# Will this change to a Trainium2 kernel pass its check?

The kernel runs 3 model parts in a row (siglip, confl, internlm) on the 8 cores of one Trainium2 chip. It is written with Tile and Bass and kept as a source tree under src/, which a build step joins into one file. The check builds it, runs it in the instruction-level simulator with the race detector on, and compares the outputs with a reference. The source before the change passes.

## The change

~~~diff
--- a/src/common/attention.py
+++ b/src/common/attention.py
@@ -1,5 +1,4 @@
 from concourse import mybir
-from src.common.warm import warm
 ALU = mybir.AluOpType
 ACT = mybir.ActivationFunctionType
 AX = mybir.AxisListType
@@ -58,14 +57,14 @@
 def out(nc, a, s, n, i, mix, bias, dh, rows):
     nc.vector.wait_ge(s.at_v, n + max(i, 3) + 1)
     nc.vector.tensor_scalar(mix(i % 2, i // 4), region(a, i, dh, rows), bias(i % 2), None, ALU.add).then_inc(s.at_x, 1)
-def run(nc, a, s, n, q, k, v, mix, bias, dh, rows, idle, between):
+def run(nc, a, s, n, q, k, v, mix, bias, dh, rows, fill, between):
     score(nc, a, s, n, 0, q, k)
     peak(nc, a, s, n, 0)
     power(nc, a, s, n, 0)
     for i in (1, 2):
         score(nc, a, s, n, i, q, k)
         peak(nc, a, s, n, i)
-    warm(nc, a, idle, PV[0][0])
+    fill()
     for i in range(COMBOS + 2):
         if i + 1 < COMBOS:
             power(nc, a, s, n, i + 1)
--- a/src/confl/attn.py
+++ b/src/confl/attn.py
@@ -1,9 +1,9 @@
 from src.common import attention, mlp, own
+from src.common.warm import warm
 from src.confl import chain, plan
 from src.confl.config import D, DH, W
 def run(nc, a, s, stream, n, outs, pieces, k0):
     nc.tensor.wait_ge(s.rot_dve, 7)
-    nc.tensor.wait_ge(s.rot_act, 4)
     rows = lambda hd: slice(64 * hd, 64 * hd + 64)
     q = lambda hd, t: a["qT"][:, hd, t * 128 : t * 128 + 128]
     k = lambda hd: a["kT"][:, 0, :]
@@ -12,7 +12,8 @@
     out = lambda h: project(nc, a, s, stream, h, outs, tuple(x + 2 * h * y for x, y in zip(pieces, (2, 1, 1))))
     half0 = out(0)
     rest = lambda: nc.tensor.wait_ge(s.rot_dve, 8)
-    attention.run(nc, a, s, n, q, k, v, mix, lambda hd: 0.0, DH, 64, 5, {0: [rest], 8: half0[0:2], 9: half0[2:4]})
+    fill = lambda: (warm(nc, a, 5, attention.PV[0][0]), nc.tensor.wait_ge(s.rot_act, 4))
+    attention.run(nc, a, s, n, q, k, v, mix, lambda hd: 0.0, DH, 64, fill, {0: [rest], 8: half0[0:2], 9: half0[2:4]})
     mlp.down(out(1), {})
     for h in range(2):
         own.seed(nc, a, s, h, k0, W)
--- a/src/confl/qkv.py
+++ b/src/confl/qkv.py
@@ -5,7 +5,7 @@
 from src.confl.config import K, SCALE
 ALU = mybir.AluOpType
 ACT = mybir.ActivationFunctionType
-ACC, SWAP, VT = (0, 1, 4), (7, 2), 3
+ACC, SWAP, VT = (0, 1, 4), (7, 2), (3, 5)
 ORDER = ((0, 1), (1, 0))
 SWAPPED = (3, 5)
 def project(nc, a, s, stream, h, arrived, vec):
@@ -36,10 +36,10 @@
     swap(first)
     part(2, 4)
     swap(second)
-    mlp.free(nc, s, VT)
+    mlp.free(nc, s, VT[h])
     t.wait_ge(s.rot_act, 2 * h + 1)
     for u in range(2):
-        x = t.transpose(a.b16(VT, 256)[:, u * 128 : u * 128 + 128], a["vraw"][:, h, u * 128 : u * 128 + 128], a["ident"][:, :])
+        x = t.transpose(a.b16(VT[h], 256)[:, u * 128 : u * 128 + 128], a["vraw"][:, h, u * 128 : u * 128 + 128], a["ident"][:, :])
     x.then_inc(s.rot_pe, 1)
 def clear(nc, a, s):
     nc.vector.wait_ge(s.at_s, 8)
@@ -60,5 +60,5 @@
             v.tensor_tensor(dst[0:64, 0, cols], raw[0:64, cols], t1[0:64, :], ALU.add)
             v.tensor_tensor(dst[64:128, 1, cols], raw[64:128, cols], t1[64:128, :], ALU.add).then_inc(s.rot_dve, 1)
     nc.scalar.wait_ge(s.rot_pe, 6 * h + 6)
-    nc.scalar.copy(a["V"][:, 2 * h : 2 * h + 2, 0:128], a.b16(VT, 256).rearrange("p (u e) -> p u e", u=2)).then_inc(s.rot_act, 1)
+    nc.scalar.copy(a["V"][:, 2 * h : 2 * h + 2, 0:128], a.b16(VT[h], 256).rearrange("p (u e) -> p u e", u=2)).then_inc(s.rot_act, 1)
 
--- a/src/siglip/attn.py
+++ b/src/siglip/attn.py
@@ -1,15 +1,22 @@
 from src.common import attention, mlp
-from src.siglip import chain, plan
+from src.siglip import chain, plan, qkv
 from src.siglip.config import D, DH
 def run(nc, a, s, stream):
     q = lambda hd, t: a["qT"][:, hd, t * 128 : t * 128 + 128]
     k = lambda hd: a["kT"][:, hd, :]
     v = lambda c, hd: a["V"][:, c, hd * DH : hd * DH + DH]
     mix = lambda hd, h: a["mixT"][0:DH, hd, h * 256 : h * 256 + 256]
-    for sem in (s.qk_dve, s.qk_act, s.v_act, s.v_dve):
+    for sem in (s.qk_dve, s.qk_act):
         nc.tensor.wait_ge(sem, 2)
+    def fill():
+        qkv.keys(nc, a, s, 1, (0, 1))
+        qkv.keep_q(nc, a, s, 1)
+        qkv.values(nc, a, s)
+    def rest():
+        for sem, n in ((s.qk_dve, 4), (s.v_act, 2), (s.v_dve, 2)):
+            nc.tensor.wait_ge(sem, n)
     half0 = project(nc, a, s, stream, 0)
-    attention.run(nc, a, s, 0, q, k, v, mix, lambda hd: a["qkvb"][0:DH, 4 + hd : 5 + hd], DH, 0, 5, {8: half0[0:3], 9: half0[3:6]})
+    attention.run(nc, a, s, 0, q, k, v, mix, lambda hd: a["qkvb"][0:DH, 4 + hd : 5 + hd], DH, 0, fill, {0: [rest], 8: half0[0:3], 9: half0[3:6]})
     mlp.down(project(nc, a, s, stream, 1), {})
     chain.loaded(nc, s, stream)
     chain.collect(nc, a, s, 0)
--- a/src/siglip/qkv.py
+++ b/src/siglip/qkv.py
@@ -6,6 +6,7 @@
 ALU = mybir.AluOpType
 ACT = mybir.ActivationFunctionType
 BANKS = (4, 7, 5, 6)
+V = (2, 6)
 def clear(nc, a, s):
     for n in ("sw_o", "qT", "kT", "mixT"):
         x = nc.gpsimd.memset(a[n][64:128, :, :], 0.0)
@@ -33,32 +34,35 @@
 def biases(nc, a, s, cols):
     nc.vector.wait_ge(s.fold_pe, 1)
     nc.vector.tensor_tensor(a["qkvb"][0:DH, :], a.f32(FOLD, 6)[0:DH, :], cols[0:DH, 0:6], ALU.add).then_inc(s.fold_dve, 1)
-def keys(nc, a, s, h):
+def keys(nc, a, s, h, parts):
     t, hall, w = nc.tensor, a[f"hall{h}"], a["sg_qkv"]
     t.wait_ge(s.gat[h], ARRIVE)
-    for g in range(4):
+    for g in parts:
         i, hd = g // 2, g % 2
         t.wait_ge(*((s.fold_w, 1), (s.fold_k, 1))[i])
         if g == 3 and h == 0:
             t.wait_ge(s.own_dve[1], 2)
+        if h and not i:
+            t.wait_ge(s.qk_dve, hd + 1)
         ps = a.f32(BANKS[g])[0:DH, h * 256 : h * 256 + 256]
         for c in range(K):
             x = t.matmul(ps, w[:, i, c, hd * DH : hd * DH + DH], tokens.half(hall, c), start=c == 0, stop=c == K - 1, skip_group_check=True)
         x.then_inc(s.qk_pe, 1)
-def keep(nc, a, s):
+def keep_q(nc, a, s, h):
+    nc.vector.wait_ge(s.zero, 2)
     nc.vector.wait_ge(s.fold_dve, 1)
-    for eng in (nc.vector, nc.scalar, nc.tensor):
-        eng.wait_ge(s.zero, 2)
-    for g in range(4):
-        i, hd = g // 2, g % 2
-        ps, b = a.f32(BANKS[g])[0:DH, :], a["qkvb"][0:DH, g : g + 1]
-        if i:
-            nc.scalar.wait_ge(s.fold_dve, 1)
-            nc.scalar.wait_ge(s.qk_pe, 5 + g)
-            nc.scalar.activation(a["kT"][0:DH, hd, :], ps, ACT.Identity, bias=b).then_inc(s.qk_act, 1)
-        else:
-            nc.vector.wait_ge(s.qk_pe, 5 + g)
-            nc.vector.tensor_scalar(a["qT"][0:DH, hd, :], ps, b, SCALE, ALU.add, ALU.mult).then_inc(s.qk_dve, 1)
+    cols = slice(h * 256, h * 256 + 256)
+    for hd in range(HEADS):
+        nc.vector.wait_ge(s.qk_pe, 6 * h + hd + 1)
+        ps, b = a.f32(BANKS[hd])[0:DH, cols], a["qkvb"][0:DH, hd : hd + 1]
+        nc.vector.tensor_scalar(a["qT"][0:DH, hd, cols], ps, b, SCALE, ALU.add, ALU.mult).then_inc(s.qk_dve, 1)
+def keep_k(nc, a, s):
+    nc.scalar.wait_ge(s.zero, 2)
+    nc.scalar.wait_ge(s.fold_dve, 1)
+    for hd in range(HEADS):
+        nc.scalar.wait_ge(s.qk_pe, 5 + hd)
+        ps, b = a.f32(BANKS[2 + hd])[0:DH, :], a["qkvb"][0:DH, 2 + hd : 3 + hd]
+        nc.scalar.activation(a["kT"][0:DH, hd, :], ps, ACT.Identity, bias=b).then_inc(s.qk_act, 1)
 def order(nc, a, s, h):
     eng, sem = ((nc.scalar, s.h1_act), (nc.vector, s.h1_dve))[h]
     out = a["h1"][:, :, h * 256 : h * 256 + 256].rearrange("p c (u r i) -> p c u r i", u=2, r=8)
@@ -68,10 +72,12 @@
 def values(nc, a, s):
     t, h1, w = nc.tensor, a["h1"], a["sg_qkv"]
     t.wait_ge(s.fold_w, 2)
-    t.wait_ge(s.fold_dve, 1)
+    t.wait_ge(s.qk_act, 2)
     for u in range(4):
-        ps = a.f32((u + 2) % 4, QKV)
+        ps = a.f32(V[u % 2], QKV)
         u % 2 or t.wait_ge(s.h1_dve if u else s.h1_act, 1)
+        if u > 1:
+            t.wait_ge((s.v_act, s.v_dve)[u % 2], 1)
         for c in range(K):
             x = t.matmul(ps, h1[:, c, u * 128 : u * 128 + 128], w[:, 2, c, :], start=c == 0, stop=c == K - 1)
         x.then_inc(s.v_pe, 1)
--- a/src/siglip/start.py
+++ b/src/siglip/start.py
@@ -18,10 +18,11 @@
     qkv.scale(nc, a, s, stream, 2)
     entry.residual(nc, a)
     qkv.biases(nc, a, s, cols)
-    for h in range(2):
-        qkv.keys(nc, a, s, h)
-        qkv.order(nc, a, s, h)
-        h or small()
-    qkv.keep(nc, a, s)
-    qkv.values(nc, a, s)
+    qkv.keys(nc, a, s, 0, range(4))
+    qkv.order(nc, a, s, 0)
+    small()
+    qkv.keep_q(nc, a, s, 0)
+    qkv.keys(nc, a, s, 1, (2, 3))
+    qkv.keep_k(nc, a, s)
+    qkv.order(nc, a, s, 1)
 
~~~

## Review

The diff splits VT in src/confl/qkv.py into banks 3 and 5, while SWAPPED there also names (3, 5), and it moves the rot_act wait in src/confl/attn.py. Which lines of src/confl/qkv.py use SWAPPED, VT, rot_pe, rot_act and rot_dve, and in what engine order do they stand?

~~~text
$ cat -n src/confl/qkv.py | sed -n '1,64p'
1	from concourse import mybir
2	from src.common import mlp, tokens
3	from src.common.exchange import ARRIVE
4	from src.confl import plan
5	from src.confl.config import K, SCALE
6	ALU = mybir.AluOpType
7	ACT = mybir.ActivationFunctionType
8	ACC, SWAP, VT = (0, 1, 4), (7, 2), 3
9	ORDER = ((0, 1), (1, 0))
10	SWAPPED = (3, 5)
11	def project(nc, a, s, stream, h, arrived, vec):
12	    t, v, hall, w = nc.tensor, nc.vector, a[f"hall{h}"], a["cw_qkv"]
13	    cols = slice(h * 256, h * 256 + 256)
14	    def part(i, n):
15	        t.wait_ge(*stream.at(plan.WQ + i))
16	        if h:
17	            t.wait_ge(*((s.rot_dve, 1), (s.rot_dve, 2), (s.rot_act, 1))[i])
18	        for c in range(K):
19	            x = t.matmul(a.f32(ACC[i], 256), w[:, i, c, :], tokens.half(hall, c), start=c == 0, stop=c == K - 1)
20	        x.then_inc(s.rot_pe, 1)
21	        if i < 2:
22	            v.wait_ge(s.rot_pe, 6 * h + n)
23	            raw = a["qraw"] if i == 0 else a["kraw"]
24	            v.tensor_scalar(raw[:, cols], a.f32(ACC[i], 256), vec("b_k" if i else "b_q"), 1.0 if i else SCALE, ALU.add, ALU.mult).then_inc(s.rot_dve, 1)
25	        else:
26	            nc.scalar.wait_ge(s.rot_pe, 6 * h + n)
27	            nc.scalar.activation(a["vraw"][:, h, :], a.f32(ACC[2], 256), ACT.Identity, bias=vec("b_v")).then_inc(s.rot_act, 1)
28	    def swap(i):
29	        mlp.free(nc, s, SWAP[i])
30	        t.wait_ge(s.rot_dve, 4 * h + (ORDER[h].index(i) + 1))
31	        t.matmul(a.f32(SWAP[i], 256), a["swap"][:, :], (a["qraw"], a["kraw"])[i][:, cols], start=True, stop=True).then_inc(s.rot_pe, 1)
32	    t.wait_ge(s.gat[h], ARRIVE * arrived)
33	    first, second = ORDER[h]
34	    part(first, 1)
35	    part(second, 2)
36	    swap(first)
37	    part(2, 4)
38	    swap(second)
39	    mlp.free(nc, s, VT)
40	    t.wait_ge(s.rot_act, 2 * h + 1)
41	    for u in range(2):
42	        x = t.transpose(a.b16(VT, 256)[:, u * 128 : u * 128 + 128], a["vraw"][:, h, u * 128 : u * 128 + 128], a["ident"][:, :])
43	    x.then_inc(s.rot_pe, 1)
44	def clear(nc, a, s):
45	    nc.vector.wait_ge(s.at_s, 8)
46	    nc.vector.memset(a["qT"][64:128, 0, :], 0.0)
47	    nc.vector.memset(a["qT"][0:64, 1, :], 0.0)
48	def rotate(nc, a, s, h):
49	    v, cols = nc.vector, slice(h * 256, h * 256 + 256)
50	    for n, i in enumerate(ORDER[h]):
51	        raw, dst = ((a["qraw"], a["qT"]), (a["kraw"], a["kT"]))[i]
52	        t1 = a["rt"][:, i, :]
53	        v.wait_ge(s.rot_pe, 6 * h + SWAPPED[n])
54	        v.tensor_tensor(t1, a.f32(SWAP[i], 256), a["sinT"][:, cols], ALU.mult)
55	        v.tensor_tensor(raw[:, cols], raw[:, cols], a["cosT"][:, cols], ALU.mult)
56	        v.drain()
57	        if i:
58	            v.tensor_tensor(dst[:, 0, cols], raw[:, cols], t1, ALU.add).then_inc(s.rot_dve, 1)
59	        else:
60	            v.tensor_tensor(dst[0:64, 0, cols], raw[0:64, cols], t1[0:64, :], ALU.add)
61	            v.tensor_tensor(dst[64:128, 1, cols], raw[64:128, cols], t1[64:128, :], ALU.add).then_inc(s.rot_dve, 1)
62	    nc.scalar.wait_ge(s.rot_pe, 6 * h + 6)
63	    nc.scalar.copy(a["V"][:, 2 * h : 2 * h + 2, 0:128], a.b16(VT, 256).rearrange("p (u e) -> p u e", u=2)).then_inc(s.rot_act, 1)
~~~

src/confl/qkv.py shows the transpose of half h waiting for mlp.free on the bank and for rot_act 2h+1, and the copy into V waiting for rot_pe 6h+6. The diff passes fill into attention.run in src/common/attention.py. Which PSUM banks do scores, transposed weights and PV use there, and which semaphores guard them before and after the fill place?

~~~text
$ cat -n src/common/attention.py | sed -n '1,80p'
1	from concourse import mybir
2	from src.common.warm import warm
3	ALU = mybir.AluOpType
4	ACT = mybir.ActivationFunctionType
5	AX = mybir.AxisListType
6	COMBOS = 8
7	SCORES = (0, 1, 3)
8	PV = ((2, 2), (4, 7))
9	def score(nc, a, s, n, i, q, k):
10	    if n + i > 2:
11	        nc.tensor.wait_ge(s.at_e, n + i - 2)
12	    nc.tensor.matmul(a.f32(SCORES[i % 3]), q(i % 2, i // 2), k(i % 2), start=True, stop=True).then_inc(s.at_s, 1)
13	def peak(nc, a, s, n, i):
14	    nc.vector.wait_ge(s.at_s, n + i + 1)
15	    nc.vector.tensor_reduce(a["sm"][:, i % 4, 0:1], a.f32(SCORES[i % 3]), AX.X, ALU.max, negate=True).then_inc(s.at_m, 1)
16	def power(nc, a, s, n, i):
17	    sm = a["sm"][:, i % 4, :]
18	    nc.scalar.wait_ge(s.at_m, n + i + 1)
19	    if n + i > 2:
20	        nc.scalar.wait_ge(s.at_t, n + i - 2)
21	    nc.scalar.activation(a["P"][:, i % 3, :], a.f32(SCORES[i % 3]), ACT.Exp, bias=sm[:, 0:1], accum_out=sm[:, 1:2]).then_inc(s.at_e, 1)
22	def scale(nc, a, s, n, i):
23	    sm, last = a["sm"][:, i % 4, :], i == COMBOS - 1
24	    nc.vector.wait_ge(s.at_e, n + i + 1)
25	    nc.vector.reciprocal(sm[:, 2:3], sm[:, 1:2]).then_inc(s.at_r, 1)
26	    eng = nc.vector if last else nc.gpsimd
27	    if last:
28	        eng.drain()
29	        eng.wait_ge(s.at_p, n + i)
30	    else:
31	        eng.wait_ge(s.at_r, n + i + 1)
32	    if n + i > 2:
33	        eng.wait_ge(s.at_t, n + i - 2)
34	    eng.tensor_scalar(a["inverse"][:, i % 3, :], a["ident"][:, :], sm[:, 2:3], None, ALU.mult).then_inc(s.at_p, 1)
35	def turn(nc, a, s, n, i):
36	    t, P, ps = nc.tensor, a["P"][:, i % 3, :], a.f32(5 + i % 2)
37	    t.wait_ge(s.at_p, n + i + 1)
38	    if n + i > 1:
39	        t.wait_ge(s.at_c, n + i - 1)
40	    for c in range(4):
41	        x = t.matmul(ps[:, c * 128 : c * 128 + 128], P[:, c * 128 : c * 128 + 128], a["inverse"][:, i % 3, :], start=True, stop=True, skip_group_check=True)
42	    x.then_inc(s.at_t, 1)
43	def keep(nc, a, s, n, i):
44	    nc.scalar.wait_ge(s.at_t, n + i + 1)
45	    if n + i > 1:
46	        nc.scalar.wait_ge(s.at_v, n + i - 1)
47	    nc.scalar.copy(a["PT"][:, i % 2, :], a.f32(5 + i % 2)).then_inc(s.at_c, 1)
48	def region(a, i, dh, rows):
49	    lo, col = rows * (i % 2), 0 if rows or i // 4 else 256 * (i % 2)
50	    return a.bank[PV[i // 4][i % 2]][lo : lo + dh, col : col + 256]
51	def weigh(nc, a, s, n, i, v, dh, rows):
52	    nc.tensor.wait_ge(s.at_c, n + i + 1)
53	    c0 = (i // 2 % 2) * 128
54	    po = region(a, i, dh, rows)[:, c0 : c0 + 128]
55	    for c in range(4):
56	        x = nc.tensor.matmul(po, v(c, i % 2), a["PT"][:, i % 2, c * 128 : c * 128 + 128], start=c == 0, stop=c == 3, skip_group_check=True)
57	    x.then_inc(s.at_v, 1)
58	def out(nc, a, s, n, i, mix, bias, dh, rows):
59	    nc.vector.wait_ge(s.at_v, n + max(i, 3) + 1)
60	    nc.vector.tensor_scalar(mix(i % 2, i // 4), region(a, i, dh, rows), bias(i % 2), None, ALU.add).then_inc(s.at_x, 1)
61	def run(nc, a, s, n, q, k, v, mix, bias, dh, rows, idle, between):
62	    score(nc, a, s, n, 0, q, k)
63	    peak(nc, a, s, n, 0)
64	    power(nc, a, s, n, 0)
65	    for i in (1, 2):
66	        score(nc, a, s, n, i, q, k)
67	        peak(nc, a, s, n, i)
68	    warm(nc, a, idle, PV[0][0])
69	    for i in range(COMBOS + 2):
70	        if i + 1 < COMBOS:
71	            power(nc, a, s, n, i + 1)
72	        if i < COMBOS:
73	            scale(nc, a, s, n, i)
74	        if i == 6:
75	            for j in (2, 3):
76	                out(nc, a, s, n, j, mix, bias, dh, rows)
77	        if i + 3 < COMBOS:
78	            score(nc, a, s, n, i + 3, q, k)
79	            peak(nc, a, s, n, i + 3)
80	        if 0 < i <= COMBOS:
~~~

The first read of src/confl/qkv.py did not show what mlp.free waits for, nor who calls project, rotate and the siglip functions that the diff renames. Where in src/ are mlp.free and warm defined, and where are they, keep, keys, values, attention.run, rotate and project called?

~~~text
$ grep -rnE 'def free|mlp\.free|qkv\.|warm\(|attention\.run|FREE|def warm|\.VT|attention\.[A-Z]' src
src/schedule.py:31:    warm(nc, a, 5, 4)
src/schedule.py:35:    warm(nc, a, 4, 4)
src/schedule.py:38:    warm(nc, a, 7, 4)
src/schedule.py:43:    cqkv.clear(nc, a, s)
src/schedule.py:49:    warm(nc, a, 3, 4)
src/schedule.py:66:    cqkv.project(nc, a, s, stream, 0, 4, C1)
src/schedule.py:68:    cqkv.rotate(nc, a, s, 0)
src/schedule.py:69:    warm(nc, a, 4, 5)
src/schedule.py:70:    cqkv.project(nc, a, s, stream, 1, 4, C1)
src/schedule.py:72:    cqkv.rotate(nc, a, s, 1)
src/schedule.py:86:        mlp.free(nc, s, b)
src/schedule.py:87:    warm(nc, a, 5, 2)
src/schedule.py:89:    warm(nc, a, 4, 2)
src/schedule.py:94:    iqkv.angles(nc, a)
src/schedule.py:111:    warm(nc, a, 5, 2)
src/schedule.py:115:        iqkv.fold(nc, a, s, stream, C(f"ilm_g{t}"), t)
src/schedule.py:136:    warm(nc, a, 20, 0)
src/schedule.py:140:    iqkv.project(nc, a, s, 7)
src/schedule.py:141:    iqkv.rotate(nc, a, s)
src/internlm/mix.py:42:    warm(nc, a, 10, 1)
src/internlm/keys.py:10:        mlp.free(nc, s, banks[i])
src/common/warm.py:1:def warm(nc, a, n, bank):
src/common/mlp.py:22:def free(nc, s, bank):
src/common/attention.py:68:    warm(nc, a, idle, PV[0][0])
src/confl/attn.py:15:    attention.run(nc, a, s, n, q, k, v, mix, lambda hd: 0.0, DH, 64, 5, {0: [rest], 8: half0[0:2], 9: half0[2:4]})
src/confl/qkv.py:29:        mlp.free(nc, s, SWAP[i])
src/confl/qkv.py:39:    mlp.free(nc, s, VT)
src/siglip/start.py:12:    qkv.clear(nc, a, s)
src/siglip/start.py:13:    qkv.scale_k(nc, a, s, stream)
src/siglip/start.py:15:        qkv.fold(nc, a, s, stream, part)
src/siglip/start.py:16:    qkv.scale(nc, a, s, stream, 0)
src/siglip/start.py:18:    qkv.scale(nc, a, s, stream, 2)
src/siglip/start.py:20:    qkv.biases(nc, a, s, cols)
src/siglip/start.py:22:        qkv.keys(nc, a, s, h)
src/siglip/start.py:23:        qkv.order(nc, a, s, h)
src/siglip/start.py:25:    qkv.keep(nc, a, s)
src/siglip/start.py:26:    qkv.values(nc, a, s)
src/siglip/attn.py:12:    attention.run(nc, a, s, 0, q, k, v, mix, lambda hd: a["qkvb"][0:DH, 4 + hd : 5 + hd], DH, 0, 5, {8: half0[0:3], 9: half0[3:6]})
~~~

src/common/attention.py puts scores in banks 0, 1, 3, transposed weights in 5 and 6, PV in 2, 2, 4, 7, with fill after three scores; only confl/attn.py and siglip/attn.py call attention.run. For siglip, which banks do fold, keys and values hold, and which engines increment zero, fold_dve, fold_w, qk_dve, v_act and v_dve in src/siglip/qkv.py?

~~~text
$ cat -n src/siglip/qkv.py | sed -n '1,80p'
1	from concourse import mybir
2	from src.common import tokens
3	from src.common.exchange import ARRIVE
4	from src.siglip import plan
5	from src.siglip.config import DH, HEADS, K, QKV, SCALE
6	ALU = mybir.AluOpType
7	ACT = mybir.ActivationFunctionType
8	BANKS = (4, 7, 5, 6)
9	def clear(nc, a, s):
10	    for n in ("sw_o", "qT", "kT", "mixT"):
11	        x = nc.gpsimd.memset(a[n][64:128, :, :], 0.0)
12	        n in ("sw_o", "mixT") and x.then_inc(s.zero, 1)
13	FOLD = 3
14	def fold(nc, a, s, stream, part):
15	    t, w, ps, bias = nc.tensor, a["sw_qkv"], a.f32(FOLD, 6), a["biasA"]
16	    t.wait_ge(s.col_dve, 1)
17	    t.wait_ge(*stream.at(plan.WQ + part))
18	    for hd in range(HEADS):
19	        out = ps[0:DH, 2 * part + hd : 2 * part + hd + 1]
20	        for c in range(K):
21	            x = t.matmul(out, w[:, part, c, hd * DH : hd * DH + DH], bias[:, c : c + 1], start=c == 0, stop=c == K - 1, skip_group_check=True)
22	    part == 2 and x.then_inc(s.fold_pe, 1)
23	def scale(nc, a, s, stream, i):
24	    nc.vector.wait_ge(*stream.at(plan.WQ + i))
25	    gain = a["gainA"][:, :].unsqueeze(2).broadcast_to([128, K, QKV])
26	    nc.vector.tensor_tensor(a["sg_qkv"][:, i, :, :], a["sw_qkv"][:, i, :, :], gain, ALU.mult).then_inc(s.fold_w, 1)
27	def scale_k(nc, a, s, stream):
28	    nc.scalar.wait_ge(s.col_dve, 1)
29	    nc.scalar.wait_ge(*stream.at(plan.WK))
30	    for c in range(K):
31	        x = nc.scalar.activation(a["sg_qkv"][:, 1, c, :], a["sw_qkv"][:, 1, c, :], ACT.Copy, scale=a["gainA"][:, c : c + 1])
32	    x.then_inc(s.fold_k, 1)
33	def biases(nc, a, s, cols):
34	    nc.vector.wait_ge(s.fold_pe, 1)
35	    nc.vector.tensor_tensor(a["qkvb"][0:DH, :], a.f32(FOLD, 6)[0:DH, :], cols[0:DH, 0:6], ALU.add).then_inc(s.fold_dve, 1)
36	def keys(nc, a, s, h):
37	    t, hall, w = nc.tensor, a[f"hall{h}"], a["sg_qkv"]
38	    t.wait_ge(s.gat[h], ARRIVE)
39	    for g in range(4):
40	        i, hd = g // 2, g % 2
41	        t.wait_ge(*((s.fold_w, 1), (s.fold_k, 1))[i])
42	        if g == 3 and h == 0:
43	            t.wait_ge(s.own_dve[1], 2)
44	        ps = a.f32(BANKS[g])[0:DH, h * 256 : h * 256 + 256]
45	        for c in range(K):
46	            x = t.matmul(ps, w[:, i, c, hd * DH : hd * DH + DH], tokens.half(hall, c), start=c == 0, stop=c == K - 1, skip_group_check=True)
47	        x.then_inc(s.qk_pe, 1)
48	def keep(nc, a, s):
49	    nc.vector.wait_ge(s.fold_dve, 1)
50	    for eng in (nc.vector, nc.scalar, nc.tensor):
51	        eng.wait_ge(s.zero, 2)
52	    for g in range(4):
53	        i, hd = g // 2, g % 2
54	        ps, b = a.f32(BANKS[g])[0:DH, :], a["qkvb"][0:DH, g : g + 1]
55	        if i:
56	            nc.scalar.wait_ge(s.fold_dve, 1)
57	            nc.scalar.wait_ge(s.qk_pe, 5 + g)
58	            nc.scalar.activation(a["kT"][0:DH, hd, :], ps, ACT.Identity, bias=b).then_inc(s.qk_act, 1)
59	        else:
60	            nc.vector.wait_ge(s.qk_pe, 5 + g)
61	            nc.vector.tensor_scalar(a["qT"][0:DH, hd, :], ps, b, SCALE, ALU.add, ALU.mult).then_inc(s.qk_dve, 1)
62	def order(nc, a, s, h):
63	    eng, sem = ((nc.scalar, s.h1_act), (nc.vector, s.h1_dve))[h]
64	    out = a["h1"][:, :, h * 256 : h * 256 + 256].rearrange("p c (u r i) -> p c u r i", u=2, r=8)
65	    src = a[f"hall{h}"][:, :, :].rearrange("p r (c u i) -> p c u r i", u=2, i=16)
66	    eng.wait_ge(s.gat[h], ARRIVE)
67	    (eng.tensor_copy if h else eng.copy)(out, src).then_inc(sem, 1)
68	def values(nc, a, s):
69	    t, h1, w = nc.tensor, a["h1"], a["sg_qkv"]
70	    t.wait_ge(s.fold_w, 2)
71	    t.wait_ge(s.fold_dve, 1)
72	    for u in range(4):
73	        ps = a.f32((u + 2) % 4, QKV)
74	        u % 2 or t.wait_ge(s.h1_dve if u else s.h1_act, 1)
75	        for c in range(K):
76	            x = t.matmul(ps, h1[:, c, u * 128 : u * 128 + 128], w[:, 2, c, :], start=c == 0, stop=c == K - 1)
77	        x.then_inc(s.v_pe, 1)
78	        eng, sem = ((nc.scalar, s.v_act), (nc.vector, s.v_dve))[u % 2]
79	        eng.wait_ge(s.v_pe, u + 1)
80	        (eng.tensor_copy if u % 2 else eng.copy)(a["V"][:, u, 0:QKV], ps).then_inc(sem, 1)
~~~

src/siglip/qkv.py shows FOLD in bank 3, keys in 4, 7, 5, 6, zero incremented by gpsimd after sw_o and mixT. The later reads of hall1, h1 and sg_qkv may outlive whatever frees that memory. Which other lines of src/ wait for qk_pe, qk_dve, qk_act, v_pe, v_act, v_dve, h1_act, h1_dve, rot_act, rot_pe, rot_dve and zero?

~~~text
$ grep -rnE '\bqk_(pe|dve|act)|\bv_(pe|act|dve)\b|h1_(act|dve)|rot_(act|pe|dve)|\.zero\b|"zero"|fold_(w|k|dve|pe)' src
src/common/sems.py:3:vec_in1 vec_in2 vec_in3 qk_pe qk_dve qk_act v_pe
src/common/sems.py:4:v_act v_dve res_pe h1_act h1_dve vec_in cst_dve vec_pe vec_dve rot_pe rot_dve
src/common/sems.py:5:rot_act tab_pe tab_dve norm_in row_in glu_pe glu_act glu_dve cv_pe cv_dve cv_tr
src/common/sems.py:6:cv_act sent sent0 norm_in2 y2_pe y2_act kt_pe kt_act il_pe il_dve il_act il_sq fold_dve il_fold
src/common/sems.py:7:fold_pe fold_w fold_k hand_pe y_dve""".split()
src/confl/attn.py:5:    nc.tensor.wait_ge(s.rot_dve, 7)
src/confl/attn.py:6:    nc.tensor.wait_ge(s.rot_act, 4)
src/confl/attn.py:14:    rest = lambda: nc.tensor.wait_ge(s.rot_dve, 8)
src/confl/qkv.py:17:            t.wait_ge(*((s.rot_dve, 1), (s.rot_dve, 2), (s.rot_act, 1))[i])
src/confl/qkv.py:20:        x.then_inc(s.rot_pe, 1)
src/confl/qkv.py:22:            v.wait_ge(s.rot_pe, 6 * h + n)
src/confl/qkv.py:24:            v.tensor_scalar(raw[:, cols], a.f32(ACC[i], 256), vec("b_k" if i else "b_q"), 1.0 if i else SCALE, ALU.add, ALU.mult).then_inc(s.rot_dve, 1)
src/confl/qkv.py:26:            nc.scalar.wait_ge(s.rot_pe, 6 * h + n)
src/confl/qkv.py:27:            nc.scalar.activation(a["vraw"][:, h, :], a.f32(ACC[2], 256), ACT.Identity, bias=vec("b_v")).then_inc(s.rot_act, 1)
src/confl/qkv.py:30:        t.wait_ge(s.rot_dve, 4 * h + (ORDER[h].index(i) + 1))
src/confl/qkv.py:31:        t.matmul(a.f32(SWAP[i], 256), a["swap"][:, :], (a["qraw"], a["kraw"])[i][:, cols], start=True, stop=True).then_inc(s.rot_pe, 1)
src/confl/qkv.py:40:    t.wait_ge(s.rot_act, 2 * h + 1)
src/confl/qkv.py:43:    x.then_inc(s.rot_pe, 1)
src/confl/qkv.py:53:        v.wait_ge(s.rot_pe, 6 * h + SWAPPED[n])
src/confl/qkv.py:58:            v.tensor_tensor(dst[:, 0, cols], raw[:, cols], t1, ALU.add).then_inc(s.rot_dve, 1)
src/confl/qkv.py:61:            v.tensor_tensor(dst[64:128, 1, cols], raw[64:128, cols], t1[64:128, :], ALU.add).then_inc(s.rot_dve, 1)
src/confl/qkv.py:62:    nc.scalar.wait_ge(s.rot_pe, 6 * h + 6)
src/confl/qkv.py:63:    nc.scalar.copy(a["V"][:, 2 * h : 2 * h + 2, 0:128], a.b16(VT, 256).rearrange("p (u e) -> p u e", u=2)).then_inc(s.rot_act, 1)
src/siglip/attn.py:9:    for sem in (s.qk_dve, s.qk_act, s.v_act, s.v_dve):
src/siglip/plan.py:28:    nc.sync.wait_ge(s.zero, 1)
src/siglip/qkv.py:12:        n in ("sw_o", "mixT") and x.then_inc(s.zero, 1)
src/siglip/qkv.py:22:    part == 2 and x.then_inc(s.fold_pe, 1)
src/siglip/qkv.py:26:    nc.vector.tensor_tensor(a["sg_qkv"][:, i, :, :], a["sw_qkv"][:, i, :, :], gain, ALU.mult).then_inc(s.fold_w, 1)
src/siglip/qkv.py:32:    x.then_inc(s.fold_k, 1)
src/siglip/qkv.py:34:    nc.vector.wait_ge(s.fold_pe, 1)
src/siglip/qkv.py:35:    nc.vector.tensor_tensor(a["qkvb"][0:DH, :], a.f32(FOLD, 6)[0:DH, :], cols[0:DH, 0:6], ALU.add).then_inc(s.fold_dve, 1)
src/siglip/qkv.py:41:        t.wait_ge(*((s.fold_w, 1), (s.fold_k, 1))[i])
src/siglip/qkv.py:47:        x.then_inc(s.qk_pe, 1)
src/siglip/qkv.py:49:    nc.vector.wait_ge(s.fold_dve, 1)
src/siglip/qkv.py:51:        eng.wait_ge(s.zero, 2)
src/siglip/qkv.py:56:            nc.scalar.wait_ge(s.fold_dve, 1)
src/siglip/qkv.py:57:            nc.scalar.wait_ge(s.qk_pe, 5 + g)
src/siglip/qkv.py:58:            nc.scalar.activation(a["kT"][0:DH, hd, :], ps, ACT.Identity, bias=b).then_inc(s.qk_act, 1)
src/siglip/qkv.py:60:            nc.vector.wait_ge(s.qk_pe, 5 + g)
src/siglip/qkv.py:61:            nc.vector.tensor_scalar(a["qT"][0:DH, hd, :], ps, b, SCALE, ALU.add, ALU.mult).then_inc(s.qk_dve, 1)
(47 lines in all)
~~~

No grep line outside src/confl and src/siglip waits for these counts; src/siglip/plan.py line 28 waits for zero 1, and 40 lines printed plus seven in src/siglip/qkv.py already read make the 47. The earlier grep named src/schedule.py lines 31 to 89. What stands around both attention calls there, and what writes banks 3 and 5?

~~~text
$ cat -n src/schedule.py | sed -n '18,92p'
18	ACT = mybir.ActivationFunctionType
19	BF = mybir.dt.bfloat16
20	def blocks(nc, a, s, stream, vs, vc, full):
21	    S, C = (lambda n: a["vecS"][:, vs.col[n] :]), (lambda n: a["vecC"][:, vc.col[n] :])
22	    C1 = lambda n: C(n)[:, 0:1]
23	    key = lambda c: keys.chunk(nc, a, s, stream, c, (4, 7))
24	    got = lambda h, k, factor, seeded=False: chain.collect(nc, a, s, h, k, factor, seeded)
25	    take = lambda h: chain.handover(nc, a, s, h, 1, 288)
26	    go = lambda h, k, n: chain.settle(nc, a, s, h, k, n)
27	    out = lambda h, k: own.launch(nc, a, s, h, k, 256)
28	    keep = lambda h, k: own.save(nc, a, s, h, k, 256)
29	    sattn.run(nc, a, s, stream)
30	    table(nc, a, ACT.Gelu_apprx_tanh, 0)
31	    warm(nc, a, 5, 4)
32	    schain.settle(nc, a, s, 0)
33	    own.launch(nc, a, s, 0, 0, 288)
34	    schain.collect(nc, a, s, 1)
35	    warm(nc, a, 4, 4)
36	    schain.settle(nc, a, s, 1)
37	    own.launch(nc, a, s, 1, 0, 288)
38	    warm(nc, a, 7, 4)
39	    up_bias = a["vecS"][:, vs.col["b_up"] : vs.col["b_up"] + 4], S("b_up_t")
40	    sff.up(nc, a, s, stream, 0, up_bias, {})
41	    tables.loaded(nc, s, stream)
42	    tables.expand(nc, a, s, stream, a["taps"])
43	    cqkv.clear(nc, a, s)
44	    sff.down(nc, a, s, stream, 0, {})
45	    sff.up(nc, a, s, stream, 1, up_bias, {3: lambda: take(0), 4: lambda: go(0, 1, 0)})
46	    sff.down(nc, a, s, stream, 1, {1: lambda: out(0, 1)})
47	    table(nc, a, ACT.Silu, 1)
48	    tables.turn(nc, a, s)
49	    warm(nc, a, 3, 4)
50	    up1 = lambda h, hooks: ff.up(nc, a, s, stream, h, "f1", 10 + 4 * h, 3, C("b_f1up"), cplan.F1UP, hooks)
51	    down1 = lambda h, hooks: ff.down(nc, a, s, stream, h, "f1", 10 + 4 * h, (24 + 4 * h, 20 + 4 * h, 4), cplan.F1DOWN, hooks)
52	    up1(0, {2: lambda: take(1), 3: lambda: go(1, 1, 0)})
53	    down1(0, {0: lambda: out(1, 1)})
54	    nc.tensor.wait_ge(s.tab_dve, 3)
55	    key(0)
56	    nc.tensor.wait_ge(s.up_act, 14)
57	    up1(1, {2: lambda: got(0, 2, 0.5), 3: lambda: go(0, 2, 1)})
58	    down1(1, {})
59	    nc.gpsimd.wait_ge(s.sct[1][1], ARRIVE * 3)
60	    out(0, 2)
61	    own.seed(nc, a, s, 1, 2, 256)
62	    key(1)
63	    got(1, 2, 0.5, True)
64	    go(1, 2, 1)
65	    nc.tensor.wait_ge(s.kt_act, 4)
66	    cqkv.project(nc, a, s, stream, 0, 4, C1)
67	    out(1, 2)
68	    cqkv.rotate(nc, a, s, 0)
69	    warm(nc, a, 4, 5)
70	    cqkv.project(nc, a, s, stream, 1, 4, C1)
71	    table(nc, a, ACT.Exp, 2)
72	    cqkv.rotate(nc, a, s, 1)
73	    keep(1, 2)
74	    outputs.send(nc, s, s.yout0, *((full[0], a[f"y0_{h}"][:, :], h) for h in range(2)))
75	    attn.run(nc, a, s, stream, 8, 4, (32, 28, 4), 3)
76	    table(nc, a, ACT.Sigmoid, 3)
77	    go(0, 3, 2)
78	    out(0, 3)
79	    key(2)
80	    keep(0, 3)
81	    got(1, 3, 1.0, True)
82	    go(1, 3, 2)
83	    out(1, 3)
84	    keep(1, 3)
85	    for b in range(4):
86	        mlp.free(nc, s, b)
87	    warm(nc, a, 5, 2)
88	    conv.glu(nc, a, s, stream, 0, 5, C1)
89	    warm(nc, a, 4, 2)
90	    conv.glu(nc, a, s, stream, 1, 5, C1)
91	    table(nc, a, ACT.Silu, 4)
92	    nc.tensor.wait_ge(s.kt_act, 6)
~~~

src/schedule.py shows project, rotate, warm into bank 5 at line 69, project of half 1, rotate, then attn.run, with no other matmul writer named between lines 70 and 75. The change now calls free for bank 5 at half 1. What does free in src/common/mlp.py wait for, and what state does it alter for later users of banks 3 and 5?

~~~text
$ cat -n src/common/mlp.py | sed -n '1,80p'
1	from concourse import mybir
2	from src.common import exchange, tokens
3	from src.common.exchange import ARRIVE
4	ACT = mybir.ActivationFunctionType
5	def up(nc, a, s, h, n, K, w, sizes, func, bias, arrived, loaded, hooks):
6	    t, hall, hid = nc.tensor, a[f"hall{h}"], a[f"hid{h}"]
7	    t.wait_ge(s.gat[h], ARRIVE * arrived)
8	    t.wait_ge(*loaded)
9	    for m, rows in enumerate(sizes):
10	        ps = a.f32((n + m) % 2, 256)
11	        free(nc, s, (n + m) % 2)
12	        if n + m > 1:
13	            t.wait_ge(s.up_act, n + m - 1)
14	        for c in range(K):
15	            i = t.matmul(ps[0:rows, :], w(c, m), tokens.half(hall, c), start=c == 0, stop=c == K - 1)
16	        i.then_inc(s.up_pe, 1)
17	        nc.scalar.wait_ge(s.up_pe, n + m + 1)
18	        nc.scalar.activation(hid[0:rows, m, :], ps[0:rows, :], func, bias=bias(m)[0:rows, 0:1]).then_inc(s.up_act, 1)
19	        hooks.get(m, lambda: None)()
20	def pieces(D):
21	    return [(u, lo, min(512, D - lo)) for u in range(2) for lo in range(0, D, 512)]
22	def free(nc, s, bank):
23	    if bank in s.pieces:
24	        nc.tensor.wait_ge(*s.pieces.pop(bank))
25	def steps(nc, a, s, h, n, D, lhs, sizes, w, ready, loaded, dve=(), later=None, banks=(2, 3)):
26	    t, part, count = nc.tensor, a[f"part{h}"], len(pieces(D)) // 2
27	    def copied(q):
28	        mine = sum(p in dve for p in range(q))
29	        return n[1] + q - mine, n[2] + mine
30	    def step(q, u, lo, cols):
31	        if q == 0:
32	            t.wait_ge(*loaded)
33	        bank = banks[(n[0] + q) % len(banks)]
34	        free(nc, s, bank)
35	        ps, on_dve = a.f32(bank, cols), q in dve
36	        s.pieces[bank] = (s.dn_dve, copied(q + 1)[1]) if on_dve else (s.dn_act, copied(q + 1)[0])
37	        for m, rows in enumerate(sizes):
38	            if q == 0 or (u == 1 and lo == 0):
39	                t.wait_ge(*ready[m] if q == 0 else ready[-1])
40	            i = t.matmul(ps, lhs(m, u), w[0:rows, m, lo : lo + cols], start=m == 0, stop=m == len(sizes) - 1)
41	        i.then_inc(s.dn_pe, 1)
42	        eng = nc.vector if on_dve else nc.scalar
43	        eng.wait_ge(s.dn_pe, n[0] + q + 1)
44	        out = part[:, u, lo : lo + cols]
45	        (eng.tensor_copy(out, ps) if on_dve else eng.copy(out, ps)).then_inc(s.dn_dve if on_dve else s.dn_act, 1)
46	        if q % count == count - 1:
47	            send = lambda: scatter(nc, a, s, h, u, D, copied(q + 1))
48	            send() if later is None else later.append(send)
49	    return [lambda q=q, p=p: step(q, *p) for q, p in enumerate(pieces(D))]
50	def down(todo, hooks):
51	    for q, step in enumerate(todo):
52	        step()
53	        hooks.get(q, lambda: None)()
54	def scatter(nc, a, s, h, u, D, copies):
55	    nc.gpsimd.wait_ge(s.dn_act, copies[0])
56	    nc.gpsimd.wait_ge(s.dn_dve, copies[1])
57	    exchange.scatter(nc, s, a[f"recv{h}"][:, u : u + 1, 0:D], a[f"part{h}"][:, u : u + 1, 0:D], s.sct[h][u])
~~~

src/common/mlp.py lines 22 to 24 show free popping a recorded copy wait for a bank from s.pieces. src/siglip/qkv.py line 43 waits for own_dve before bank 6, so another step likely uses that bank too. Which other lines of src/ name PSUM banks through a.f32, a.b16, a.bank or a banks tuple, and do any touch bank 5, 6 or 3 near these phases?

~~~text
$ grep -rnE 'a\.(f32|b16|bank)\b|banks ?=|BANKS? ?=|own_dve' src
src/prologue.py:24:    ps = a.f32(7, vs.w)
src/prologue.py:74:    ps = a.f32(7, vs.w)
src/prologue.py:79:        ps = a.f32((2, 4)[i], vec.w)
src/internlm/mix.py:6:BANKS = (7, 4)
src/internlm/mix.py:10:    nc.tensor.matmul(a.f32(6, 256), a["perm"][:, :], a["y1_1"][:, :], start=True, stop=True).then_inc(s.y2_pe, 1)
src/internlm/mix.py:12:    nc.scalar.copy(a["y2"][:, :], a.f32(6, 256)).then_inc(s.y2_act, 1)
src/internlm/mix.py:23:        ps, mine = a.f32(bank, 2 * n), slice(half * n, half * n + n)
src/internlm/mix.py:38:    t, ps = nc.tensor, a.f32(OUT, 256)
src/internlm/spread.py:6:BANK = 6
src/internlm/spread.py:13:    nc.tensor.wait_ge(s.own_dve[1], own_done)
src/internlm/spread.py:14:    nc.tensor.matmul(a.f32(BANK, 1), a["gsum"][:, :], a["mv"][:, 1, 0:1], start=True, stop=True).then_inc(s.il_pe, 1)
src/internlm/spread.py:18:    v.tensor_scalar(tot[:, 1:2], a.f32(BANK, 1), -1.0 / 256, -EPS, ALU.mult, ALU.add)
src/internlm/scores.py:8:    t, ps = nc.tensor, a.f32(2, 256)
src/internlm/scores.py:22:    t.transpose(a.b16(6, B), a["vT"][:, :], a["ident"][:, :]).then_inc(s.il_pe, 1)
src/internlm/scores.py:24:    nc.scalar.copy(a["vN"][:, :], a.b16(6, B)).then_inc(s.il_act, 1)
src/internlm/scores.py:27:        x = t.transpose(a.f32(3, 256)[:, g * 128 : g * 128 + 128], a["sT"][:, g * 128 : g * 128 + 128], a["ident32"][:, :])
src/internlm/scores.py:31:    return a.bank[1][:, 256:258]
src/internlm/scores.py:33:    v, sc = a.f32(3, 256).rearrange("p (g s) -> p g s", g=2), nc.scalar
src/internlm/scores.py:58:    pt = a.b16(4, 256)
src/internlm/qkv.py:31:            x = t.matmul(a.bank[bank][:, lo : lo + B], w, tokens.tile(a["hall1"], c, 1), start=c == 0, stop=c == K - 1)
src/internlm/qkv.py:34:    nc.scalar.copy(a["vT"][:, :], a.f32(7, B)).then_inc(s.il_act, 1)
src/internlm/qkv.py:48:    turn(nc, a, by_group(a.f32(0, 2 * B)), by_group(a["it1"][:, :]), q).then_inc(s.il_dve, 1)
src/internlm/qkv.py:50:    turn(nc, a, a.f32(1, B), a["it2"][:, 0:B], a["rot"][:, :])
src/internlm/keys.py:9:        ps, n = a.b16(banks[i]), 2 * c + i
src/internlm/keys.py:19:        src = a.b16(banks[i]).rearrange("p (r b q) -> p b q r", r=GROUP, b=plan.KB)
src/common/warm.py:4:        nc.tensor.matmul(a.f32(bank), a["ident"][:, :], zeros, start=True, stop=True, skip_group_check=True)
src/common/arena.py:5:BANKS = 8
src/common/mlp.py:10:        ps = a.f32((n + m) % 2, 256)
src/common/mlp.py:25:def steps(nc, a, s, h, n, D, lhs, sizes, w, ready, loaded, dve=(), later=None, banks=(2, 3)):
src/common/mlp.py:35:        ps, on_dve = a.f32(bank, cols), q in dve
src/common/own.py:6:BANK = 5
src/common/own.py:11:    return a.f32(BANK + h, W) if k in DIRECT[h] else a["xown"][:, h, 0:W]
src/common/own.py:15:    return a.bank[BANK + h][:, 500:502]
src/common/own.py:19:    t, ps, direct = nc.tensor, a.f32(BANK + h, W), k in DIRECT[h]
src/common/own.py:20:    t.wait_ge(s.own_dve[h], 2 * k + 2)
src/common/own.py:27:    t, ps, recv, sel = nc.tensor, a.f32(BANK + h, W), a[f"recv{h}"], ones(a, h, k)[0]
src/common/own.py:38:        v.scalar_tensor_tensor(x, a.f32(BANK + h, W), factor, x, ALU.mult, ALU.add)
src/common/own.py:49:    v.scalar_tensor_tensor(mv[:, 1:2], mv[:, 0:1], mv[:, 0:1], mv[:, 1:2], ALU.mult, ALU.add).then_inc(s.own_dve[h], 1)
src/common/own.py:51:    nc.tensor.wait_ge(s.own_dve[h], 2 * k + 3)
src/common/own.py:68:    v.transpose(a[f"hsend{h}"][:, 0:W].rearrange("p (c t) -> p c t", c=K), xn.rearrange("p (q c) -> p c q", c=K)).then_inc(s.own_dve[h], 1)
(81 lines in all)
~~~

The grep shows src/common/own.py with BANK 5, giving bank 5 to half 0 and bank 6 to half 1, and a DIRECT list under which values stay in PSUM. The new VT bank 5 and the new siglip value bank 6 meet those. When does own.py read banks 5 and 6 for the last time before these writes, and what waits for it?

~~~text
$ cat -n src/common/own.py | sed -n '1,80p'
1	from concourse import mybir
2	from src.common import exchange
3	from src.common.exchange import ARRIVE
4	from src.common.rsqrt import rsqrt1
5	ALU = mybir.AluOpType
6	BANK = 5
7	BIAS = (0, 1, 4, 5, 6, 7)
8	DIRECT = ((3, 4), (2, 3, 4, 5))
9	HALVED = (2, 5)
10	def place(a, h, k, W):
11	    return a.f32(BANK + h, W) if k in DIRECT[h] else a["xown"][:, h, 0:W]
12	def ones(a, h, k):
13	    return (a["selh"], a["selgh"]) if k in DIRECT[h] and k in HALVED else (a["sel"], a["selg"])
14	def stat(a, h):
15	    return a.bank[BANK + h][:, 500:502]
16	def epsilon(nc, a, h, k, first):
17	    return nc.tensor.matmul(stat(a, h), a["ones1"][:, :], a["eps"][:, int(k > 0), :], start=first, stop=False, skip_group_check=True)
18	def seed(nc, a, s, h, k, W):
19	    t, ps, direct = nc.tensor, a.f32(BANK + h, W), k in DIRECT[h]
20	    t.wait_ge(s.own_dve[h], 2 * k + 2)
21	    t.wait_ge(s.own_act[h], sum(j < k for j in DIRECT[h]))
22	    if direct:
23	        t.matmul(ps, a["ident32"][:, :], a["xown"][:, h, 0:W], start=True, stop=False, skip_group_check=True)
24	    epsilon(nc, a, h, k, not direct)
25	    t.matmul(ps, ones(a, h, k)[1][:, :], a["brow"][:, BIAS[k], 0:W], start=False, stop=False, skip_group_check=True)
26	def total(nc, a, s, h, k, W):
27	    t, ps, recv, sel = nc.tensor, a.f32(BANK + h, W), a[f"recv{h}"], ones(a, h, k)[0]
28	    for u in range(2):
29	        t.wait_ge(s.sct[h][u], ARRIVE * (k + 1))
30	        for g in range(4):
31	            i = t.matmul(ps[32 * g : 32 * g + 32, :], sel[:, u, :], recv[:, u, g * W : g * W + W], start=False, stop=u == 1, skip_group_check=True)
32	    i.then_inc(s.own_pe[h], 1)
33	def add(nc, a, s, h, k, W, factor):
34	    v, x = nc.vector, a["xown"][:, h, 0:W]
35	    v.drain()
36	    v.wait_ge(s.own_pe[h], 2 * k + 2)
37	    if k not in DIRECT[h]:
38	        v.scalar_tensor_tensor(x, a.f32(BANK + h, W), factor, x, ALU.mult, ALU.add)
39	        v.drain()
40	def update(nc, a, s, h, k, W, factor=1.0):
41	    add(nc, a, s, h, k, W, factor)
42	    rows(nc, a, s, h, place(a, h, k, W))
43	def rows(nc, a, s, h, x):
44	    v, st, mv = nc.vector, a["st"][:, h, :], a["mv"][:, h, :]
45	    v.bn_stats(st, x)
46	    v.drain()
47	    v.bn_aggr(mv, st)
48	    v.drain()
49	    v.scalar_tensor_tensor(mv[:, 1:2], mv[:, 0:1], mv[:, 0:1], mv[:, 1:2], ALU.mult, ALU.add).then_inc(s.own_dve[h], 1)
50	def average(nc, a, s, h, k):
51	    nc.tensor.wait_ge(s.own_dve[h], 2 * k + 3)
52	    nc.tensor.matmul(stat(a, h), a["gsum"][:, :], a["mv"][:, h, :], start=False, stop=True, skip_group_check=True).then_inc(s.own_pe[h], 1)
53	def moments(nc, a, s, h, k):
54	    v, ps, tot = nc.vector, stat(a, h), a["tot"][:, h, :]
55	    v.wait_ge(s.own_pe[h], 2 * k + 3)
56	    v.tensor_scalar(tot[:, 2:3], ps[:, 0:1], ps[:, 0:1], ps[:, 1:2], ALU.mult, ALU.subtract)
57	    return ps[:, 0:1], rsqrt1(v, tot[:, 2:3], a["nw"][:, h, :])
58	def normalize(nc, a, s, h, k, W, gain, bias):
59	    v, xn, tmp = nc.vector, a[f"xn{h}"][:, 0:W], a[f"tmp{h}"][:, 0:W]
60	    mean, r = moments(nc, a, s, h, k)
61	    v.scalar_tensor_tensor(tmp, place(a, h, k, W), mean, gain, ALU.subtract, ALU.mult)
62	    v.drain()
63	    v.scalar_tensor_tensor(xn, tmp, r, bias, ALU.mult, ALU.add)
64	    turn(nc, a, s, h, W)
65	def turn(nc, a, s, h, W):
66	    v, xn, K = nc.vector, a[f"xn{h}"][:, 0:W], W // 32
67	    v.drain()
68	    v.transpose(a[f"hsend{h}"][:, 0:W].rearrange("p (c t) -> p c t", c=K), xn.rearrange("p (q c) -> p c q", c=K)).then_inc(s.own_dve[h], 1)
69	def save(nc, a, s, h, k, W):
70	    nc.scalar.wait_ge(s.own_dve[h], 2 * k + 4)
71	    nc.scalar.copy(a["xown"][:, h, 0:W], place(a, h, k, W)).then_inc(s.own_act[h], 1)
72	def launch(nc, a, s, h, k, W, hold=True):
73	    nc.gpsimd.wait_ge(s.own_dve[h], 2 * k + 4)
74	    exchange.gather(nc, s, a[f"hall{h}"][:, :, 0:W], a[f"hsend{h}"][:, 0:W], s.gat[h])
75	    if hold:
76	        nc.gpsimd.wait_ge(s.gat[h], ARRIVE * (k + 2))
~~~

src/common/own.py shows half 0 at k 2 reads bank 5 before own_dve[0] 8, which launch waits for before gather into gat[0]; project of half 0 waits for that arrival, so no later bank 5 reader stands open. Siglip now reads h1, hall1 and sg_qkv in fill, placed after power in attention.run. Where are h1, sg_qkv and P, PT, inverse, sm, V placed?

~~~text
$ grep -rnE '"(h1|sg_qkv|sw_qkv|P|PT|inverse|sm|V|qkvb|mixT)"|\bh1\b.*=|hall.*(place|at\(|alloc|tile\(|: *\()|def (alloc|put|place|free|over|share|alias)|SBUF|alloc_sbuf' src
src/common/arena.py:9:        slab = nc.alloc_sbuf_tensor("arena", [128, nbytes], mybir.dt.uint8)
src/common/arena.py:13:    def place(self, table):
src/common/arena.py:18:            self.t[name] = self.nc.alloc_sbuf_tensor_at(name, shape, dtype, offset=self.base + offset)
src/common/mlp.py:22:def free(nc, s, bank):
src/common/plan.py:19:                ("vecC", F, 128, 64), ("taps", F, 128, 17), ("brow", BF, 4, 8, 288), ("qkvb", F, 128, 6))
src/common/plan.py:30:    yield chain(31744, 40960, ("h1", BF, 128, 9, 512))
src/common/plan.py:33:    yield chain(55296, 67776, ("qT", BF, 128, 2, 512), ("kT", BF, 128, 2, 512), ("V", BF, 128, 4, 144), ("P", BF, 128, 3, 512),
src/common/plan.py:34:                ("PT", BF, 128, 2, 512), ("mixT", BF, 128, 2, 512), ("sm", F, 128, 4, 4))
src/common/plan.py:40:    yield chain(68288, 70336, ("inverse", BF, 128, 3, 128))
src/common/plan.py:46:    yield chain(94880, 128480, ("sw_qkv", BF, 128, 3, 9, 144), ("sw_o", BF, 128, 2, 1152), ("sw_up", BF, 128, 9, 538), ("sw_down", BF, 128, 5, 1152))
src/common/plan.py:55:    yield chain(191968, 208352, ("rowT", BF, 1, 2048), ("sg_qkv", BF, 128, 3, 9, 144))
src/common/own.py:10:def place(a, h, k, W):
src/common/attention.py:15:    nc.vector.tensor_reduce(a["sm"][:, i % 4, 0:1], a.f32(SCORES[i % 3]), AX.X, ALU.max, negate=True).then_inc(s.at_m, 1)
src/common/attention.py:17:    sm = a["sm"][:, i % 4, :]
src/common/attention.py:21:    nc.scalar.activation(a["P"][:, i % 3, :], a.f32(SCORES[i % 3]), ACT.Exp, bias=sm[:, 0:1], accum_out=sm[:, 1:2]).then_inc(s.at_e, 1)
src/common/attention.py:23:    sm, last = a["sm"][:, i % 4, :], i == COMBOS - 1
src/common/attention.py:34:    eng.tensor_scalar(a["inverse"][:, i % 3, :], a["ident"][:, :], sm[:, 2:3], None, ALU.mult).then_inc(s.at_p, 1)
src/common/attention.py:36:    t, P, ps = nc.tensor, a["P"][:, i % 3, :], a.f32(5 + i % 2)
src/common/attention.py:41:        x = t.matmul(ps[:, c * 128 : c * 128 + 128], P[:, c * 128 : c * 128 + 128], a["inverse"][:, i % 3, :], start=True, stop=True, skip_group_check=True)
src/common/attention.py:47:    nc.scalar.copy(a["PT"][:, i % 2, :], a.f32(5 + i % 2)).then_inc(s.at_c, 1)
src/common/attention.py:56:        x = nc.tensor.matmul(po, v(c, i % 2), a["PT"][:, i % 2, c * 128 : c * 128 + 128], start=c == 0, stop=c == 3, skip_group_check=True)
src/confl/attn.py:10:    v = lambda c, hd: a["V"][:, c, hd * DH : hd * DH + DH]
src/confl/attn.py:11:    mix = lambda hd, h: a["mixT"][rows(hd), 0, h * 256 : h * 256 + 256]
src/confl/attn.py:21:    lhs = lambda m, u: a["mixT"][:, 0, h * 256 + u * 128 : h * 256 + u * 128 + 128]
src/confl/conv.py:62:            nc.scalar.activation(a["mixT"][:, 0, h * 256 : h * 256 + 256], a.b16(2 + h, 256), ACT.Silu, bias=vec("b_dw"), scale=vec("g_dw")).then_inc(s.cv_act, 1)
src/confl/conv.py:64:    lhs = lambda m, u: a["mixT"][:, 0, h * 256 + u * 128 : h * 256 + u * 128 + 128]
src/confl/qkv.py:63:    nc.scalar.copy(a["V"][:, 2 * h : 2 * h + 2, 0:128], a.b16(VT, 256).rearrange("p (u e) -> p u e", u=2)).then_inc(s.rot_act, 1)
src/build.py:181:    def place(name):
src/siglip/attn.py:7:    v = lambda c, hd: a["V"][:, c, hd * DH : hd * DH + DH]
src/siglip/attn.py:8:    mix = lambda hd, h: a["mixT"][0:DH, hd, h * 256 : h * 256 + 256]
src/siglip/attn.py:12:    attention.run(nc, a, s, 0, q, k, v, mix, lambda hd: a["qkvb"][0:DH, 4 + hd : 5 + hd], DH, 0, 5, {8: half0[0:3], 9: half0[3:6]})
src/siglip/attn.py:17:    lhs = lambda m, u: a["mixT"][:, m, h * 256 + u * 128 : h * 256 + u * 128 + 128]
src/siglip/plan.py:18:        stream.load(nc.scalar, WQ + i, a["sw_qkv"][:, i, :, :], rows(g(n), 9))
src/siglip/qkv.py:10:    for n in ("sw_o", "qT", "kT", "mixT"):
src/siglip/qkv.py:12:        n in ("sw_o", "mixT") and x.then_inc(s.zero, 1)
src/siglip/qkv.py:15:    t, w, ps, bias = nc.tensor, a["sw_qkv"], a.f32(FOLD, 6), a["biasA"]
src/siglip/qkv.py:26:    nc.vector.tensor_tensor(a["sg_qkv"][:, i, :, :], a["sw_qkv"][:, i, :, :], gain, ALU.mult).then_inc(s.fold_w, 1)
src/siglip/qkv.py:31:        x = nc.scalar.activation(a["sg_qkv"][:, 1, c, :], a["sw_qkv"][:, 1, c, :], ACT.Copy, scale=a["gainA"][:, c : c + 1])
src/siglip/qkv.py:35:    nc.vector.tensor_tensor(a["qkvb"][0:DH, :], a.f32(FOLD, 6)[0:DH, :], cols[0:DH, 0:6], ALU.add).then_inc(s.fold_dve, 1)
src/siglip/qkv.py:37:    t, hall, w = nc.tensor, a[f"hall{h}"], a["sg_qkv"]
(45 lines in all)
~~~

The grep put h1 at 31744 to 40960, qT to sm at 55296 to 67776, inverse at 68288, sg_qkv in the chain from 191968 of src/common/plan.py. Which other tiles cover these ranges and those of hall1 and the streamed weights, and could one be written in siglip attention or soon after?

~~~text
$ cat -n src/common/plan.py | sed -n '1,66p'
1	from concourse import mybir
2	BF, F = mybir.dt.bfloat16, mybir.dt.float32
3	SLAB = 208896
4	def chain(o, end, *items):
5	    out = {}
6	    for name, dtype, *shape in items:
7	        n = 4 if dtype == F else 2
8	        for s in shape[1:]:
9	            n *= s
10	        out[name] = (o, shape, dtype)
11	        o += -(-n // 32) * 32
12	    assert o <= end, (items[0][0], o, end)
13	    return out
14	def constants():
15	    yield chain(0, 2176, ("ident", BF, 128, 128), ("sel", BF, 128, 2, 32), ("gsum", F, 128, 128), ("selg", BF, 4, 128),
16	                ("perm", BF, 128, 128), ("fold", F, 128, 32), ("ident32", F, 128, 128), ("junk", F, 128, 8), ("ones", F, 128, 1))
17	    yield chain(208352, 208896, ("ones1", F, 1, 128), ("eps", F, 1, 2, 2))
18	    yield chain(2176, 11072, ("biasA", BF, 128, 9), ("gainA", F, 128, 9), ("vecS", F, 128, 64),
19	                ("vecC", F, 128, 64), ("taps", F, 128, 17), ("brow", BF, 4, 8, 288), ("qkvb", F, 128, 6))
20	def owner():
21	    both = lambda name, dtype, n: ((name + "0", dtype, 128, n), (name + "1", dtype, 128, n))
22	    yield chain(11072, 22528, ("xown", F, 128, 2, 288), *both("xn", BF, 288), *both("tmp", F, 288),
23	                *both("hsend", BF, 288), ("st", F, 128, 2, 6), ("mv", F, 128, 2, 2), ("tot", F, 128, 2, 4), ("nw", F, 128, 2, 8),
24	                *both("y0_", BF, 288), *both("y1_", BF, 256), ("y2", BF, 128, 256),
25	                ("selh", BF, 128, 2, 32), ("selgh", BF, 4, 128))
26	def exchange():
27	    both = lambda name, *shape: ((name + "0", BF, *shape), (name + "1", BF, *shape))
28	    yield chain(22528, 55296, *both("hall", 128, 8, 288), *both("part", 128, 2, 1152), *both("recv", 128, 2, 1152), *both("hid", 128, 5, 256))
29	    yield chain(50176, 55296, ("y2all", BF, 128, 8, 256))
30	    yield chain(31744, 40960, ("h1", BF, 128, 9, 512))
31	    yield chain(50176, 55296, ("x64", BF, 64, 1152))
32	def scratch():
33	    yield chain(55296, 67776, ("qT", BF, 128, 2, 512), ("kT", BF, 128, 2, 512), ("V", BF, 128, 4, 144), ("P", BF, 128, 3, 512),
34	                ("PT", BF, 128, 2, 512), ("mixT", BF, 128, 2, 512), ("sm", F, 128, 4, 4))
35	    yield chain(55296, 67776, ("rowS", BF, 1, 5632))
36	    yield chain(67776, 86272, ("cs", BF, 128, 2, 4, 32), ("cexp", BF, 128, 8, 128), ("cosT", BF, 128, 512), ("sinT", BF, 128, 512),
37	                ("swap", BF, 128, 128), ("diag", BF, 128, 15, 128), ("uT", BF, 128, 526), ("qraw", BF, 128, 512), ("kraw", BF, 128, 512),
38	                ("vraw", BF, 128, 2, 256), ("rt", F, 128, 2, 256), ("sig", F, 128, 2, 256), ("cst", F, 128, 4, 6), ("cmv", F, 128, 4, 2),
39	                ("csq", F, 128, 2, 4), ("ctot", F, 128, 2, 4), ("cstall", F, 128, 8, 8), ("cn", BF, 128, 4, 128))
40	    yield chain(68288, 70336, ("inverse", BF, 128, 3, 128))
41	    yield chain(67776, 86272, ("it1", F, 128, 256), ("it2", F, 128, 128), ("rot", F, 128, 128), ("prod", F, 128, 256), ("vT", BF, 128, 128),
42	                ("vN", BF, 128, 128), ("qI", BF, 128, 128, 2), ("sT", F, 128, 256), ("im", F, 128, 4), ("isum", F, 128, 8),
43	                ("iP", F, 128, 2, 128), ("iPb", BF, 128, 2, 128), ("idiag", BF, 128, 2, 128), ("iPT", BF, 128, 128, 2), ("mixI", BF, 128, 2, 128), ("y2o", BF, 128, 256))
44	def weights():
45	    yield chain(86272, 94464, ("normS", BF, 128, 2, 288), ("normL", BF, 128, 10, 256))
46	    yield chain(94880, 128480, ("sw_qkv", BF, 128, 3, 9, 144), ("sw_o", BF, 128, 2, 1152), ("sw_up", BF, 128, 9, 538), ("sw_down", BF, 128, 5, 1152))
47	    yield chain(94464, 102656, ("v0", BF, 128, 32, 128))
48	    yield chain(102656, 110848, ("v1", BF, 128, 32, 128))
49	    yield chain(112096, 128480, ("v2", BF, 128, 32, 128), ("v3", BF, 128, 32, 128))
50	    yield chain(128480, 175584, ("cw_f1up", BF, 128, 8, 512), ("cw_f1down", BF, 128, 4, 1024), ("cw_qkv", BF, 128, 3, 8, 128), ("cw_o", BF, 128, 1, 1024),
51	                ("cw_pw1", BF, 128, 2, 8, 128), ("cw_pw2", BF, 128, 1, 1024), ("cw_f2up", BF, 128, 8, 512), ("cw_f2down", BF, 128, 4, 1024))
52	    yield chain(128480, 144864, ("iw_q", BF, 128, 16, 256), ("iw_k", BF, 128, 16, 128), ("iw_v", BF, 128, 16, 128))
53	    yield chain(144864, 153056, ("iw_o", BF, 128, 16, 256))
54	    yield chain(175584, SLAB, ("kTc", BF, 128, 128, 128))
55	    yield chain(191968, 208352, ("rowT", BF, 1, 2048), ("sg_qkv", BF, 128, 3, 9, 144))
56	    yield chain(175584, 191968, ("rowC", BF, 1, 4096))
57	def tables():
58	    for part in (constants, owner, exchange, scratch, weights):
59	        yield from part()
~~~

src/common/plan.py puts h1 (9216 bytes from 31744) exactly on part0 and part1, rowS from 55296 over qT, and sg_qkv under kTc. Keep_q now writes qT just after small(), before half 1 keys. Which lines define small and read rowS, and where in the attention.run loop do between, turn and weigh stand?

~~~text
$ grep -rnE 'small|rowS|rowT|between|vec_pe|vec_dve|turn\(nc, a, s, n|weigh\(nc|keep\(nc, a, s, n' src
src/prologue.py:11:    vectors.load(nc.sync, vs, a["rowS"], s.vec_in, slice(splan.FIRST))
src/prologue.py:18:    vectors.load(nc.sync, vs, a["rowS"], s.vec_in1, slice(splan.FIRST, None))
src/prologue.py:19:    vectors.load(nc.sync, vt, a["rowT"], s.vec_in3)
src/prologue.py:25:    vectors.columns(nc, a, vs, a["rowS"], ps, (s.vec_in, 16 * splan.FIRST), s.vec_pe, slice(0, 18))
src/prologue.py:26:    nc.vector.wait_ge(s.vec_pe, 1)
src/prologue.py:30:def small(nc, a, s, stream, ins, rows):
src/prologue.py:44:    nc.sync.wait_ge(s.vec_pe, 4)
src/prologue.py:76:    vectors.columns(nc, a, vs, a["rowS"], ps, (s.vec_in1, 16 * (len(vs.loads) - splan.FIRST)), s.vec_pe, slice(18, None))
src/prologue.py:77:    vectors.keep(nc, ps, a["vecS"][:, 0 : vs.w], (s.vec_pe, 2), s.vec_dve)
src/prologue.py:78:    for i, (vec, row, sem, out) in enumerate(((vt, "rowT", s.vec_in3, "taps"), (vc, "rowC", s.vec_in2, "vecC"))):
src/prologue.py:80:        vectors.columns(nc, a, vec, a[row], ps, (sem, 16 * len(vec.loads)), s.vec_pe)
src/prologue.py:81:        vectors.keep(nc, ps, a[out][:, 0 : vec.w], (s.vec_pe, 3 + i), s.vec_dve)
src/prologue.py:83:        eng.wait_ge(s.vec_dve, 3)
src/schedule.py:164:                  lambda: prologue.small(nc, a, s, stream, ins, norms[:, :]))
src/common/plan.py:35:    yield chain(55296, 67776, ("rowS", BF, 1, 5632))
src/common/plan.py:55:    yield chain(191968, 208352, ("rowT", BF, 1, 2048), ("sg_qkv", BF, 128, 3, 9, 144))
src/common/attention.py:35:def turn(nc, a, s, n, i):
src/common/attention.py:43:def keep(nc, a, s, n, i):
src/common/attention.py:51:def weigh(nc, a, s, n, i, v, dh, rows):
src/common/attention.py:61:def run(nc, a, s, n, q, k, v, mix, bias, dh, rows, idle, between):
src/common/attention.py:81:            keep(nc, a, s, n, i - 1)
src/common/attention.py:83:            weigh(nc, a, s, n, i - 2, v, dh, rows)
src/common/attention.py:87:            turn(nc, a, s, n, i)
src/common/attention.py:88:        for step in between.get(i, ()):
src/common/sems.py:4:v_act v_dve res_pe h1_act h1_dve vec_in cst_dve vec_pe vec_dve rot_pe rot_dve
src/siglip/start.py:4:def run(nc, a, s, stream, cols, finish, small):
src/siglip/start.py:24:        h or small()
~~~

The last grep showed rowS read through columns at src/prologue.py 25 and 76, and between at src/common/attention.py 88, after turn(i); weigh serves i-2. Line 76 uses bank 7, which in the old order held half 0 keys across small(), so it likely belongs to finish. The loader in src/build.py was not read. Does the changed kernel pass the check?

## Verdict

1. Conformer: half 1's V transpose moves from bank 3 to bank 5, and rot_act 4 is awaited in fill, after three scores. Score 2 overwrites bank 3; its reader is half 0's copy (rot_act 2), covered by rot_act 3 at qkv.py:40. Turn(0) overwrites bank 5 and weigh reads V; both follow fill.
2. Bank 5 also belongs to own half 0. At k 2 its reads precede own_dve[0] 8, which launch awaits before the gather; project(0) waits for gat[0]. Half 0 is seeded again only after attention. Closed.
3. SigLIP counts: half 0 keys give qk_pe 1-4, half 1 keys 5-6 for K, 7-8 for Q. keep_k waits 5, 6; keep_q waits 1, 2, then 7, 8. They match.
4. The tensor waits for zero and fold_dve now come through qk_dve and qk_act. Values reuse bank 6 after qk_act 2; u 2 and 3 wait for v_act 1 and v_dve 1.
5. Rest follows turn(0), which needs bank 5 (qk_act 2), and precedes turn(1) in bank 6, weigh in bank 2 and score 4.
6. Heaviest risk: late reads of h1 and hall1. part0/part1 cover h1, but their copies follow dn_pe, later on the tensor queue; hall1's next gather needs every core's scatter. Ordered.
7. qT over rowS: qk_pe follows the rowS reads if finish, emitted before keys, holds them; likely. start.py's head and build.py stay unread, a small open risk.
8. No wait cycle was found.

Forecast: passes.

## The check

~~~text
tile_stack_siglip_confl_internlm.py: 41 modules, 1560 lines
Relative error of output 0 in the simulator: 3.650e-03
Relative error of output 1 in the simulator: 4.978e-03
Relative error of output 2 in the simulator: 6.420e-03
1 passed
~~~

## What the pass rests on

The run passed on all 8 cores with errors of 3.650e-03 to 6.420e-03. The rot_act 4, qk_dve 4, v_act 2 and v_dve 2 waits have likely second covers: the copies precede power or scale on their queues, and turn waits for those through at_p. The bank reuse in values shows no such cover. Does removing its wait bring a race report?

The new values function puts u 0 and 2 into bank 2, and u 1 and 3 into bank 6; the old one gave each u a bank of its own. The wait for v_act 1 or v_dve 1 holds the tensor engine until the scalar copy of u 0 or the vector copy of u 1 has left its bank. Without it the matmuls of u 2 and u 3 overwrite those banks with nothing ordering them after the copies, since h1_dve 1 is met earlier, so the race detector should likely report the pair.

~~~diff
--- a/src/siglip/qkv.py
+++ b/src/siglip/qkv.py
@@ -76,8 +76,6 @@
     for u in range(4):
         ps = a.f32(V[u % 2], QKV)
         u % 2 or t.wait_ge(s.h1_dve if u else s.h1_act, 1)
-        if u > 1:
-            t.wait_ge((s.v_act, s.v_dve)[u % 2], 1)
         for c in range(K):
             x = t.matmul(ps, h1[:, c, u * 128 : u * 128 + 128], w[:, 2, c, :], start=c == 0, stop=c == K - 1)
         x.then_inc(s.v_pe, 1)
~~~

Data race: the race detector likely raises RaceCondition on PSUM bank 2, between the u 2 matmul of values on the tensor engine and the scalar engine's copy of u 0 into V.

~~~text
tile_stack_siglip_confl_internlm.py: 41 modules, 1558 lines
E   concourse.bass_interp.WorkerRaceCondition: Worker process crashed during simulation: 1 (exit code 1), 2 (exit code 1), 3 (exit code 1), 4 (exit code 1), 5 (exit code 1), 6 (exit code 1), 7 (exit code 1), 8 (exit code 1)
E   Worker 1 raised bass_rust.PsumBankConflict: PSUM bank conflict (core 0): PE WRITE(bank2) and the earlier Activation READ(bank2) both use PSUM bank 2, partitions 0-31, and nothing orders them: the earlier instruction is Activation instruction #31 and engine PE is only synchronized with Activation instructions through #29. Two engines may not access one 2048-byte PSUM bank within the same 32-partition quadrant at the same time, reads included and whether or not their bytes overlap (here partitions 0-127 on Activation and 0-127 on PE): the bank is one single-ported RAM per partition and the hardware does not arbitrate. On trn2 the NEFF runs to completion and NRT reports TRAINIUM_NC_ERROR_TYPE_PSUM_COLLISION (NRT_EXEC_COMPLETED_WITH_ERR, code 1004), a colliding read can return corrupted data and a colliding Activation or DVE write is mostly dropped; measured for every pairing of a PE write, an Activation read or write and a DVE read or write in one block, clean across quadrants and across banks. Order the two with a semaphore wait, or put them on different banks. (neuron-cc's schedul
E   Prior Instruction I-757 : ACT TensorCopy wait:S[v_pe]>=1 out=[dt.bfloat16@timed_kernel/V_143_set:[[576, 128], [1, 144]]] in=[dt.float32@bank2_set:[[512, 128], [1, 144]]]  update:S[v_act]++1 layer=timed_kernel
E   Current Instruction I-770 :  PE Matmult wait:S[h1_dve]>=1 out=[dt.float32@bank2_set:[[512, 128], [1, 144]]] in=[dt.bfloat16@timed_kernel/sg_qkv_208_set+2592:[[3888, 128], [1, 144]], dt.bfloat16@timed_kernel/h1_139_set+256:[[4608, 128], [1, 128]]] start_tensor_calc=True stop_tensor_calc=False tile_size=(128, 128) tile_position=(0, 0)  layer=timed_kernel
E   Prior READ AP: PhysicalAccessPattern(ap=[[512, 128], [1, 144]], offset=0, dtype=dt.float32, dynamic_ap_info=None, memref='bank2', memsetref='bank2_set', shape_register=None, bass_ap=None)
E   Current WRITE AP: PhysicalAccessPattern(ap=[[512, 128], [1, 144]], offset=0, dtype=dt.float32, dynamic_ap_info=None, memref='bank2', memsetref='bank2_set', shape_register=None, bass_ap=None)
E   Prior Instruction Traceback:
E     File "test_sim_stack_siglip_confl_internlm.py", line 1161, in test_tile_stack_siglip_confl_internlm
E       _rtest()
E     File "test_sim_stack_siglip_confl_internlm.py", line 867, in test_tile_stack_siglip_confl_internlm
E       _ret = tile_stack_siglip_confl_internlm_kernel(tc, ins, outs)
E     File "src/main.py:6, in tile_stack_siglip_confl_internlm_kernel
E       schedule__run(tc, ins, outs)
E     File "src/schedule.py:166, in schedule__run
E       schedule__blocks(nc, a, s, stream, vs, vc, full)
E     File "src/schedule.py:29, in schedule__blocks
E       siglip_attn__run(nc, a, s, stream)
E     File "src/siglip/attn.py:19, in siglip_attn__run
E       common_attention__run(nc, a, s, 0, q, k, v, mix, lambda hd: a["qkvb"][0:siglip_config__DH, 4 + hd : 5 + hd], siglip_config__DH, 0, fill, {0: [rest], 8: half0[0:3], 9: half0[3:6]})
E     File "src/common/attention.py:67, in common_attention__run
E       fill()
E     File "src/siglip/attn.py:14, in fill
E       siglip_qkv__values(nc, a, s)
E     File "src/siglip/qkv.py:84, in siglip_qkv__values
E       (eng.tensor_copy if u % 2 else eng.copy)(a["V"][:, u, 0:siglip_config__QKV], ps).then_inc(sem, 1)
E   Current Instruction Traceback:
E     File "test_sim_stack_siglip_confl_internlm.py", line 1161, in test_tile_stack_siglip_confl_internlm
E       _rtest()
E     File "test_sim_stack_siglip_confl_internlm.py", line 867, in test_tile_stack_siglip_confl_internlm
E       _ret = tile_stack_siglip_confl_internlm_kernel(tc, ins, outs)
E     File "src/main.py:6, in tile_stack_siglip_confl_internlm_kernel
E       schedule__run(tc, ins, outs)
E     File "src/schedule.py:166, in schedule__run
E       schedule__blocks(nc, a, s, stream, vs, vc, full)
E     File "src/schedule.py:29, in schedule__blocks
E       siglip_attn__run(nc, a, s, stream)
E     File "src/siglip/attn.py:19, in siglip_attn__run
E       common_attention__run(nc, a, s, 0, q, k, v, mix, lambda hd: a["qkvb"][0:siglip_config__DH, 4 + hd : 5 + hd], siglip_config__DH, 0, fill, {0: [rest], 8: half0[0:3], 9: half0[3:6]})
E     File "src/common/attention.py:67, in common_attention__run
E       fill()
...
E       siglip_qkv__values(nc, a, s)
E     File "src/siglip/qkv.py:80, in siglip_qkv__values
E       x = t.matmul(ps, h1[:, c, u * 128 : u * 128 + 128], w[:, 2, c, :], start=c == 0, stop=c == siglip_config__K - 1)
E   (The other workers' errors are in this exception's `raised`, and on stderr.)
1 failed
~~~

## Why

In the changed src/siglip/qkv.py, values puts u 0 and 2 into bank 2 and u 1 and 3 into bank 6; the tensor engine waits for v_act 1 before u 2 and for v_dve 1 before u 3, and that version passed. With both waits removed, the run stopped at the u 2 matmul, unordered with the scalar engine's copy of u 0 out of bank 2. The runs do not isolate the v_dve wait or the change's other waits.

The verdict was right; the try's forecast slipped on the report's name: it named RaceCondition, and PsumBankConflict was raised on the forecast pair.

Here the kernel passed with a separate bank for each u before the change, and with shared banks plus waits for the earlier copies after it, but failed with shared banks and no such waits.

Read before the verdict: src/confl/qkv.py:1-64, src/common/attention.py:1-80, src/siglip/qkv.py:1-80, src/schedule.py:18-92, src/common/mlp.py:1-80, src/common/own.py:1-80, src/common/plan.py:1-66.
